# Will this change to a Trainium2 kernel pass its check?

The kernel runs 3 model parts in a row (cnx2, whispe, mpt1b) on the 8 cores of one Trainium2 chip. It is written with Tile and Bass and kept as a source tree under src/, which a build step joins into one file. The check builds it, runs it in the instruction-level simulator with the race detector on, and compares the outputs with a reference. The source before the change passes.

## The change

~~~diff
--- a/src/common/root.py
+++ b/src/common/root.py
@@ -2,7 +2,7 @@
 from concourse.replica_groups import get_cc_xor_peer_info
 from src.common.consts import BF
 PARTS = {"y0": (0, 4, (0, 64)), "y0B": (512, 2, (0, 32)), "y10": (0, 2, (0, 64)), "y11": (256, 2, (32, 96))}
-PLAN = {"land_y10": ("kt", 0, [128, 2, 1024], BF), "land_y11": ("kt", 4096, [128, 2, 1024], BF)}
+PLAN = {"land_y10": ("wa", 0, [128, 2, 1024], BF), "land_y11": ("wa", 4096, [128, 2, 1024], BF)}
 ARRIVALS = tuple(PLAN)
 def few(mask, n):
     bits = [1 << b for b in range(16) if mask >> b & 1][:n]
--- a/src/mpt1b/fold.py
+++ b/src/mpt1b/fold.py
@@ -1,16 +1,18 @@
 from src.common.consts import ALU
-def fold(g, s, n, alone=False, tiles=range(8)):
+def scale(g, s, n, tiles=range(8)):
+    t, L, nc = g.t, g.lanes, g.nc
+    w, cols = t[f"w{n}3"], t["cols3"]
+    marks = {k: L.act.mark(nc.scalar.mul(w[:, k, :], w[:, k, :], cols[:, k:k + 1])) for k in tiles}
+    s.done(marks[tiles[-1]], w, cols)
+    return marks
+def add(g, s, n, marks, tiles):
     t, L, nc = g.t, g.lanes, g.nc
     w, cols = t[f"w{n}3"], t["cols3"]
     for k in tiles:
-        if alone:
-            first = L.dve.mark(nc.vector.tensor_scalar_mul(w[:, k, :], w[:, k, :], cols[:, k:k + 1]))
-        else:
-            first = L.act.mark(nc.scalar.mul(w[:, k, :], w[:, k, :], cols[:, k:k + 1]))
-        L.dve.wait(first)
+        L.dve.wait(marks[k])
         m = L.dve.mark(nc.vector.scalar_tensor_tensor(w[:, k, :], w[:, 8 + k, :], cols[:, 8 + k:9 + k], w[:, k, :], ALU.mult, ALU.add))
     s.done(m, w, cols)
-    if not alone:
-        s.done(first, w, cols)
     return m
+def fold(g, s, n):
+    return add(g, s, n, scale(g, s, n), range(8))
 
--- a/src/schedule.py
+++ b/src/schedule.py
@@ -11,7 +11,7 @@
 from src.common.warm import act_table, warm
 from src.mpt1b import load as load3, mix as mix3, out as out3, qkv as qkv3
 from src.mpt1b.cache import flip
-from src.mpt1b.fold import fold as fold3
+from src.mpt1b import fold as fold3
 from src.mpt1b.scores import scores
 from src.whispe import config as config2, load as load2, mlp, mlp_first
 from src.whispe.attend import Attention
@@ -87,7 +87,7 @@
         down1.down(g, s, 3, only=1, ring="down1 rest")
         for c in range(1, 4):
             flip(g, s, c)
-        fold3(g, s, "q")
+        fold3.fold(g, s, "q")
     st.issue("load.o2", g.wo2, sent=[t["hs2b"]])
     a = g.attention = Attention(g)
     with L.section("whispe.first") as s:
@@ -167,12 +167,13 @@
     with L.section("whispe.owned") as s:
         for c in (4, 5):
             flip(g, s, c, ring="late")
-        fold3(g, s, "k", tiles=range(4))
+        m_k = g.m_k = fold3.scale(g, s, "k")
+        fold3.add(g, s, "k", m_k, range(4))
         mlp_first.owned(g, s, b[0])
     mlp_first.send_owned(g)
     with L.section("whispe.normB") as s:
         m = oproj(g, s, False, b[4])
-        m, _ = pair_norm(g, s, "_B", b[4][:], t["zB"], b[4], [m], keep=t["x2B"])
+        m, _ = pair_norm(g, s, "_B", b[4][:], t["zB"], b[4], [m], keep=t["x2B"], meanwhile=lambda: fold3.add(g, s, "k", m_k, (4, 5)))
         flip(g, s, 6, ring="late", dve_too=False)
         to_mlp = t["zB"], pair_blocks, (b[5], b[6]), [((t["hsBa"], t["hsBb"]), t["cols2"], config2.COL_GM, config2.COL_BM)], ([m], [m])
         to_channels(g, s, *to_mlp, chunks=(0,))
@@ -181,24 +182,22 @@
     for c in "ab":
         g.ex.gather(t["hm" + c][:], t["hsB" + c][:], "R p k c -> S p R k c")
     with L.section("mpt1b.gap") as s:
-        fold3(g, s, "k", tiles=range(4, 8))
         flip(g, s, 7, ring="late", dve_too=False)
         merge(g, s, True, b[0])
-        warm(g, s, 2, b[4], t["wdn2"])
+        warm(g, s, 4, b[4], t["wdn2"])
     st.issue("load.V", load3.out_weights(g) + g.V, sent=[t["hsBa"]])
 def next_token(g):
     t, b, L = g.t, g.banks, g.lanes
     with L.section("mpt1b.queries") as s:
         m = mlp_first.total(g, s)
-        m, _ = pair_norm(g, s, "_3", t["y1A"][:], t["z3"], t["y1A"], [m])
+        m, _ = pair_norm(g, s, "_3", t["y1A"][:], t["z3"], t["y1A"], [m], meanwhile=lambda: fold3.add(g, s, "k", g.m_k, (6, 7)))
         m = qkv3.channels(g, s, b[1:3], [m])
         qkv3.queries(g, s, b[0], m)
     for n in ("y0", "y0B"):
         g.root.collect(n, t[n], 8)
-    with L.section("mpt1b.scores") as s:
-        m_v = fold3(g, s, "v")
+    with L.section("whispe.up") as s:
+        m_v = fold3.fold(g, s, "v")
         mlp.up(g, s, (b[4], b[5], b[7], b[3]))
-        m = scores(g, s, b[1], b[2])
     for c in range(3):
         with L.section(f"whispe.down{c}") as s:
             mlp.down(g, s, c)
@@ -206,6 +205,12 @@
     g.stream.issue("gate.y0", [], sent=[t["yp22"]])
     for n in ("y0", "y0B"):
         g.root.store(n, g.outs[0])
+    with L.section("mpt1b.scores") as s:
+        m = scores(g, s, b[1], b[2])
+    for c in range(2):
+        with L.section(f"whispe.total{c}") as s:
+            mlp.total(g, s, c, b[4])
+        g.root.gather(f"y1{c}", t[f"y1{c}"])
     g.ex.known(*(t[f"V{c}"] for c in range(8)))
     with L.section("mpt1b.mix") as s:
         m = mix3.weights(g, s, b[0], b[2], (*m, qkv3.values(g, s, b[1], m_v)))
@@ -213,10 +218,6 @@
     mix3.send(g)
 def end(g):
     t, b, L = g.t, g.banks, g.lanes
-    for c in range(2):
-        with L.section(f"whispe.total{c}") as s:
-            mlp.total(g, s, c, b[4])
-        g.root.gather(f"y1{c}", t[f"y1{c}"])
     with L.section("mpt1b.project") as s:
         out3.project(g, s, b[0])
     out3.send(g)
~~~

## Review

The change moves land_y10 and land_y11 from kt to wa and reorders the sections in src/schedule.py. In which order does the first part of src/schedule.py lay out sections, banks and streams?

~~~text
$ cat -n src/schedule.py | sed -n '1,80p'
1	from src.cnx2 import down as down1, grn, load as load1, norm as norm1
2	from src.cnx2.conv import conv
3	from src.cnx2.fold import fold
4	from src.cnx2.merge import merge
5	from src.cnx2.up import up
6	from src.common import consts
7	from src.common.consts import ACT
8	from src.common.norm import pair_norm
9	from src.common.order import Ring
10	from src.common.transpose import columns, pair_blocks, to_channels
11	from src.common.warm import act_table, warm
12	from src.mpt1b import load as load3, mix as mix3, out as out3, qkv as qkv3
13	from src.mpt1b.cache import flip
14	from src.mpt1b.fold import fold as fold3
15	from src.mpt1b.scores import scores
16	from src.whispe import config as config2, load as load2, mlp, mlp_first
17	from src.whispe.attend import Attention
18	from src.whispe.oproj import oproj
19	from src.whispe.qkv import qkv
20	def run(g):
21	    b = g.banks
22	    g.rings = {"flip": Ring(*b[3:7]), "late": Ring(b[3], b[7]), "down1": Ring(*b[0:6]), "down1 rest": Ring(b[1], b[2]), "down2": Ring(*(b[i] for i in (4, 5, 7, 0, 3, 6, 2)))}
23	    begin(g)
24	    layer_1(g)
25	    enter_whispe(g)
26	    first_rows(g)
27	    own_rows(g)
28	    next_token(g)
29	    end(g)
30	def begin(g):
31	    nc, t, st = g.nc, g.t, g.stream
32	    st.issue("load.window", load1.window(g))
33	    st.issue("load.vectors1", load1.vectors(g), queue=nc.scalar)
34	    consts.identities(nc, t, g.lanes)
35	    with g.lanes.section("begin.warm") as s:
36	        warm(g, s, 3, g.banks[5], t["brows"], by="ones")
37	    st.issue("load.up1", load1.up_weights(g))
38	    g.K, g.V = load3.cache(g, "K"), load3.cache(g, "V")
39	    g.wo2, g.mlp2, g.w3 = load2.out_weights(g), load2.mlp(g), load3.weights(g)
40	    st.issue("load.down1", load1.down_weights(g) + load2.vectors(g) + load2.bias_rows(g) + load3.vectors(g))
41	def layer_1(g):
42	    t, b, st, L = g.t, g.banks, g.stream, g.lanes
43	    with L.section("cnx2.rows") as s:
44	        act_table(g, ACT.Gelu_apprx_tanh)
45	        norm1.channels(g, s, norm1.norm(g, s, conv(g, s)))
46	    norm1.send(g)
47	    with L.section("cnx2.gap") as s:
48	        warm(g, s, 20, b[7], t["wup1a"])
49	        fold(g, s)
50	        columns(g, s, t["rows2"], config2.N_COLS, b[0], t["cols2"])
51	    st.issue("load.residual", load1.residual(g), queue=g.nc.scalar)
52	    st.issue("load.K0", g.K[:4] + load2.qkv_weights(g), after=[t["h14"]])
53	    consts.selections(g.nc, t, L)
54	    qkv3.slope_bias(g)
55	    with L.section("cnx2.up") as s:
56	        mix3.clear_weights(g, s)
57	        grn.sizes(g, s, b[7], up(g, s))
58	    grn.send(g)
59	    st.issue("load.wq", g.w3[:1] + g.K[4:5])
60	    with L.section("cnx2.gap2") as s:
61	        flip(g, s, 0)
62	        columns(g, s, t["rows3"], 16, b[1], t["cols3"])
63	    for c in range(3):
64	        with L.section(f"cnx2.down{c}") as s:
65	            ready = None
66	            if c == 0:
67	                ready = grn.scale(g, s)
68	                act_table(g, ACT.Exp)
69	            down1.down(g, s, c, ready)
70	        down1.send(g, c)
71	    st.issue("load.K5", g.K[5:6], sent=[t["yp11"]])
72	    with L.section("cnx2.owned") as s:
73	        down1.down(g, s, 3, only=0)
74	        m = merge(g, s, False, b[6])
75	        m, _ = pair_norm(g, s, "_2", b[6][:], t["z2"], b[6], [m], keep=t["y0"])
76	        to_whispe = t["z2"], pair_blocks, (b[7], b[0]), [((t["hs2a"], t["hs2b"]), t["cols2"], config2.COL_GA, config2.COL_BA)], ([m], [m])
77	        to_channels(g, s, *to_whispe, chunks=(0,))
78	    with L.section("cnx2.owned2") as s:
79	        to_channels(g, s, *to_whispe, chunks=(1,))
80	def enter_whispe(g):
~~~

The first part of src/schedule.py is printed. In which order do the sections from line 161 to the end stand, and what does the tail of the kernel do after mpt1b.project?

~~~text
$ cat -n src/schedule.py | sed -n '161,228p'
161	        a.keep(s, 7)
162	    a.send()
163	    down1.send(g, 3)
164	def own_rows(g):
165	    t, b, st, L = g.t, g.banks, g.stream, g.lanes
166	    st.issue("load.wv", g.w3[2:], sent=[t["mixT"]])
167	    with L.section("whispe.owned") as s:
168	        for c in (4, 5):
169	            flip(g, s, c, ring="late")
170	        fold3(g, s, "k", tiles=range(4))
171	        mlp_first.owned(g, s, b[0])
172	    mlp_first.send_owned(g)
173	    with L.section("whispe.normB") as s:
174	        m = oproj(g, s, False, b[4])
175	        m, _ = pair_norm(g, s, "_B", b[4][:], t["zB"], b[4], [m], keep=t["x2B"])
176	        flip(g, s, 6, ring="late", dve_too=False)
177	        to_mlp = t["zB"], pair_blocks, (b[5], b[6]), [((t["hsBa"], t["hsBb"]), t["cols2"], config2.COL_GM, config2.COL_BM)], ([m], [m])
178	        to_channels(g, s, *to_mlp, chunks=(0,))
179	    with L.section("whispe.normB2") as s:
180	        to_channels(g, s, *to_mlp, chunks=(1,))
181	    for c in "ab":
182	        g.ex.gather(t["hm" + c][:], t["hsB" + c][:], "R p k c -> S p R k c")
183	    with L.section("mpt1b.gap") as s:
184	        fold3(g, s, "k", tiles=range(4, 8))
185	        flip(g, s, 7, ring="late", dve_too=False)
186	        merge(g, s, True, b[0])
187	        warm(g, s, 2, b[4], t["wdn2"])
188	    st.issue("load.V", load3.out_weights(g) + g.V, sent=[t["hsBa"]])
189	def next_token(g):
190	    t, b, L = g.t, g.banks, g.lanes
191	    with L.section("mpt1b.queries") as s:
192	        m = mlp_first.total(g, s)
193	        m, _ = pair_norm(g, s, "_3", t["y1A"][:], t["z3"], t["y1A"], [m])
194	        m = qkv3.channels(g, s, b[1:3], [m])
195	        qkv3.queries(g, s, b[0], m)
196	    for n in ("y0", "y0B"):
197	        g.root.collect(n, t[n], 8)
198	    with L.section("mpt1b.scores") as s:
199	        m_v = fold3(g, s, "v")
200	        mlp.up(g, s, (b[4], b[5], b[7], b[3]))
201	        m = scores(g, s, b[1], b[2])
202	    for c in range(3):
203	        with L.section(f"whispe.down{c}") as s:
204	            mlp.down(g, s, c)
205	        mlp.send(g, c)
206	    g.stream.issue("gate.y0", [], sent=[t["yp22"]])
207	    for n in ("y0", "y0B"):
208	        g.root.store(n, g.outs[0])
209	    g.ex.known(*(t[f"V{c}"] for c in range(8)))
210	    with L.section("mpt1b.mix") as s:
211	        m = mix3.weights(g, s, b[0], b[2], (*m, qkv3.values(g, s, b[1], m_v)))
212	        mix3.cache(g, s, b[6], m, lambda: out3.residual(g, s, (b[5], b[7])))
213	    mix3.send(g)
214	def end(g):
215	    t, b, L = g.t, g.banks, g.lanes
216	    for c in range(2):
217	        with L.section(f"whispe.total{c}") as s:
218	            mlp.total(g, s, c, b[4])
219	        g.root.gather(f"y1{c}", t[f"y1{c}"])
220	    with L.section("mpt1b.project") as s:
221	        out3.project(g, s, b[0])
222	    out3.send(g)
223	    g.stream.known(*(t[n] for n in ("wv3", *(f"V{c}" for c in range(8)), "wo3", "rsA", "hma", "hmb", "yr13", "yr20", "yr21", "yr22", "rmix3")))
224	    for c in range(2):
225	        g.root.store_gathered(f"y1{c}", g.outs[1])
226	    with L.section("mpt1b.finish") as s:
227	        out3.finish(g, s)
228	    out3.store(g)
~~~

The change moves the landing tiles in src/common/root.py. Who gathers and stores land_y10 and land_y11?

~~~text
$ cat -n src/common/root.py | sed -n '1,42p'
1	from concourse import mybir
2	from concourse.replica_groups import get_cc_xor_peer_info
3	from src.common.consts import BF
4	PARTS = {"y0": (0, 4, (0, 64)), "y0B": (512, 2, (0, 32)), "y10": (0, 2, (0, 64)), "y11": (256, 2, (32, 96))}
5	PLAN = {"land_y10": ("kt", 0, [128, 2, 1024], BF), "land_y11": ("kt", 4096, [128, 2, 1024], BF)}
6	ARRIVALS = tuple(PLAN)
7	def few(mask, n):
8	    bits = [1 << b for b in range(16) if mask >> b & 1][:n]
9	    assert len(bits) == n, (mask, n)
10	    return sum(bits)
11	class Root:
12	    def __init__(self, g):
13	        self.g = g
14	        self.bufs = {n: g.nc.dram_tensor(f"root_{n}", [128 * PARTS[n][1], 1024], BF) for n in ("y0", "y0B")}
15	    def arrivals(self):
16	        return [b[:, :] for b in self.bufs.values()]
17	    def collect(self, name, src, engines):
18	        cc, sem, buf, (_, tiles, starts) = self.g.ex.cc, self.g.ex.slot(), self.bufs[name], PARTS[name]
19	        places = buf[:, :].rearrange("(t r i) (h c) -> r h t i c", r=8, i=16, h=2)
20	        for arm in self.g.tc.SwitchCoreId([mybir.EngineType.Pool], n=128):
21	            rank = arm.logical % 8
22	            to = get_cc_xor_peer_info(arm.logical, rank, node_id_4=arm.node_id_4)
23	            for h in range(2):
24	                cc.remote_dma(places[rank, h], src[starts[h]:starts[h] + 16 * tiles, :], remote_sem=sem, pid=to.peer_pid, routing_id=to.peer_routing_id, dma_engine_mask=few(to.peer_dma_mask, engines))
25	            if rank == 0:
26	                cc.wait_inc(sem, 16 * engines, acquire=[buf[:, :]])
27	    def store(self, name, out):
28	        first, tiles, _ = PARTS[name]
29	        for _ in self.only():
30	            self.g.nc.sync.dma_start(out=out[first:first + 128 * tiles, :], in_=self.bufs[name][:, :])
31	    def gather(self, name, src):
32	        land, (_, tiles, starts) = self.g.t[f"land_{name}"], PARTS[name]
33	        for h in range(2):
34	            self.g.ex.gather(land[:, :, 512 * h:512 * h + 512], src[starts[h]:starts[h] + 16 * tiles, :], "R (t i) c -> S (R i) t c", sizes={"t": tiles}, final=True)
35	    def only(self):
36	        for arm in self.g.tc.SwitchCoreId([mybir.EngineType.SP], n=128):
37	            if arm.logical % 8 == 0:
38	                yield
39	    def store_gathered(self, name, out):
40	        first, tiles, _ = PARTS[name]
41	        for _ in self.only():
42	            self.g.nc.sync.dma_start(out=out[first:first + 128 * tiles, :].rearrange("(t p) c -> p t c", p=128), in_=self.g.t[f"land_{name}"][:])
~~~

How do the lanes, sections, marks and waits of src/common/order.py order the engines, and what does done record?

~~~text
$ cat -n src/common/order.py | sed -n '1,59p'
1	from contextlib import contextmanager
2	class Lane:
3	    def __init__(self, tc, engine, name):
4	        self.engine, self.sem, self.n, self.base = engine, tc.alloc_semaphore(name), 0, 0
5	    def mark(self, inst):
6	        inst.then_inc(self.sem, 1)
7	        self.n += 1
8	        return self, self.n
9	    def wait(self, *marks):
10	        need = {}
11	        for lane, n in marks:
12	            need[lane] = max(n, need.get(lane, 0))
13	        for lane, n in need.items():
14	            if n > lane.base:
15	                self.engine.wait_ge(lane.sem, n - lane.base)
16	class Ring:
17	    def __init__(self, *slots):
18	        self.slots, self.credits, self.n = slots, [()] * len(slots), 0
19	    def take(self, lane):
20	        at = self.n % len(self.slots)
21	        self.n += 1
22	        lane.wait(*self.credits[at])
23	        return at, self.slots[at]
24	    def give(self, at, *marks):
25	        self.credits[at] = marks
26	class Section:
27	    def __init__(self, settled):
28	        self.table, self.tail, self.settled, self.read = {}, [], settled, {}
29	    def done(self, mark, *tensors):
30	        lane, n = mark
31	        self.read.update({id(t): t for t in tensors if id(t) in self.settled})
32	        tensors = [t for t in tensors if id(t) not in self.settled]
33	        if tensors:
34	            self.table.setdefault((lane.sem, n - lane.base), []).extend(t[:] for t in tensors)
35	    def last(self, lane, *tensors):
36	        self.tail.append((lane, tensors))
37	class Lanes:
38	    def __init__(self, tc):
39	        nc = tc.nc
40	        self.tc = tc
41	        self.pe, self.act, self.dve, self.pool = (
42	            Lane(tc, e, n) for e, n in ((nc.tensor, "pe"), (nc.scalar, "act"), (nc.vector, "dve"), (nc.gpsimd, "pool")))
43	        self.all = (self.pe, self.act, self.dve, self.pool)
44	        self.settled = set()
45	    def settle(self, *tensors):
46	        self.settled |= {id(t) for t in tensors}
47	    @contextmanager
48	    def section(self, name):
49	        s = Section(self.settled)
50	        with self.tc.tile_critical(name=name, done=s.table):
51	            yield s
52	            for lane, tensors in s.tail:
53	                s.done((lane, lane.n), *tensors)
54	            used = [lane for lane in self.all if lane.n > lane.base]
55	            for lane in used:
56	                s.table.setdefault((lane.sem, lane.n - lane.base), [])
57	            s.table.setdefault((used[0].sem, 1), []).extend(t[:] for t in s.read.values())
58	        for lane in self.all:
59	            lane.base = lane.n
~~~

The lines showed a Lane.wait that skips marks at or below the lane base, and banks passed by hand in src/schedule.py. Which tiles does each plan place in wa, at which offset and shape?

~~~text
$ grep -rnE '"(wa|kt|ks)"|ARRIVALS|PLAN' src
src/mpt1b/plan.py:3:PLAN = {
src/mpt1b/plan.py:4:    **{f"K{c}": ("ks", 4096 * c, [128, PER, 2, 128], BF) for c in range(CHUNKS)},
src/mpt1b/plan.py:5:    **{f"V{c}": ("ks", 4096 * c, [128, PER, 2, 128], BF) for c in range(CHUNKS)},
src/mpt1b/plan.py:6:    **{f"KT{c}": ("kt", 4096 * c, [128, PER, 2, 2, 64], BF) for c in range(CHUNKS)},
src/mpt1b/plan.py:7:    "wq3": ("wa", 0, [128, 16, 256], BF), "wk3": ("wa", 8192, [128, 16, 256], BF), "wv3": ("d", 0, [128, 16, 256], BF),
src/mpt1b/plan.py:18:ARRIVALS = ("rmix3", "ry2")
src/main.py:27:        for plan in (consts.PLAN, plan1.PLAN, plan2.PLAN, plan3.PLAN, root.PLAN):
src/main.py:35:        arrivals = [t[n][:] for n in plan1.ARRIVALS + plan2.ARRIVALS + plan3.ARRIVALS + root.ARRIVALS] + g.root.arrivals()
src/cnx2/plan.py:3:PLAN = {
src/cnx2/plan.py:4:    "wup1a": ("wa", 0, [128, 4, 512], BF), "wup1b": ("wa", 4096, [128, 4, 512], BF), "wdn1": ("wa", 8192, [128, 4, 1024], BF),
src/cnx2/plan.py:20:ARRIVALS = (*(f"h1{c}" for c in range(OWN // ROWS)), "allp1", "yr10", "yr11", "yr12", "yr13")
src/common/arena.py:6:    ("wa", 16384),
src/common/arena.py:8:    ("ks", 32768),
src/common/arena.py:9:    ("kt", 32768),
src/common/root.py:5:PLAN = {"land_y10": ("kt", 0, [128, 2, 1024], BF), "land_y11": ("kt", 4096, [128, 2, 1024], BF)}
src/common/root.py:6:ARRIVALS = tuple(PLAN)
src/common/consts.py:10:PLAN = {
src/whispe/plan.py:4:PLAN = {
src/whispe/plan.py:27:ARRIVALS = ("h2a", "h2b", "hma", "hmb", "yA", "rmixA", "rmix", "rypAa", "rypAb", "rsA", "yr20", "yr21", "yr22")
~~~

The lines showed mlp.up called with banks b[4], b[5], b[7] and b[3], mlp.total with b[4], and mlp.down and mlp.send without a bank. Which tiles and PSUM banks does src/whispe/mlp.py read and write in each?

~~~text
$ cat -n src/whispe/mlp.py | sed -n '1,46p'
1	from src.common.consts import ACT, ALU
2	from src.common.partials import add_terms, tile_sums
3	from src.common.warm import act_table
4	from src.whispe.config import CHUNKS, COL_UP, ROW_DOWN, tile_of
5	def up_term(g, m, kk, bank):
6	    t = g.t
7	    return g.nc.tensor.matmul(bank[:], t["wup2"][:, tile_of(kk), 128 * m:128 * m + 128], t["hm" + "ab"[kk // 4]][:, :, kk % 4, :], start=(kk == 0), stop=(kk == 7))
8	def up(g, s, banks):
9	    for m, bank in enumerate(banks):
10	        for kk in range(4):
11	            up_term(g, m, kk, bank)
12	    for m, bank in enumerate(banks):
13	        for kk in range(4, 8):
14	            mm = up_term(g, m, kk, bank)
15	        gelu(g, s, m, bank, g.lanes.pe.mark(mm))
16	    act_table(g, ACT.Exp)
17	def gelu(g, s, m, bank, mm):
18	    t, L, nc = g.t, g.lanes, g.nc
19	    s.done(mm, t["wup2"], t["hma"], t["hmb"], bank)
20	    L.act.wait(mm)
21	    out, src = t["hid2"][:, m, :].rearrange("p (m r i) -> p r m i", r=8, i=16), bank[:].rearrange("p (r m i) -> p r m i", r=8, i=16)
22	    m_a = L.act.mark(nc.scalar.activation(out, src, ACT.Gelu_apprx_tanh, bias=t["cols2"][:, COL_UP + m:COL_UP + m + 1]))
23	    s.done(m_a, t["hid2"], t["cols2"], bank)
24	def down(g, s, c, *after):
25	    t = g.t
26	    g.lanes.pe.wait(*after)
27	    for n, tile in enumerate(CHUNKS[c]):
28	        m = tile_sums(g, s, lambda k: t["hid2"][:, k, tile * 128:(tile + 1) * 128], t["wdn2"], g.rings["down2"], (t[f"yp2{c}"], n))
29	    s.done(m, t["hid2"], t["wdn2"])
30	def send(g, c):
31	    t = g.t
32	    g.ex.scatter(t[f"yr2{c}"][:], t[f"yp2{c}"][:], "R (S i) t c -> S (R i) t c", sizes={"i": 16})
33	def total(g, s, half, bank):
34	    t, L, nc = g.t, g.lanes, g.nc
35	    rows = slice(32 * half, 32 * half + 32)
36	    places = [slice(64 * h + 32 * half, 64 * h + 32 * half + 32) for h in range(2)]
37	    bias = (lambda h: t["pick"][:, ROW_DOWN, :32], lambda h, cols: t["brows"][:, cols])
38	    if half == 0:
39	        add_terms(g, s, bank, [slice(64 * h + 32, 64 * h + 64) for h in range(2)], [bias], [t["pick"], t["brows"]])
40	    terms, arrived = [bias], []
41	    for c in ((0,), (1, 2))[half]:
42	        arrived.append(t[f"yr2{c}"])
43	        for n, tile in enumerate(CHUNKS[c]):
44	            terms.append((lambda h, k=tile: t["sel"][:, k, rows], lambda h, cols, a=arrived[-1], n=n: a[:, n, cols]))
45	    L.dve.wait(add_terms(g, s, bank, places, terms, [t["pick"], t["brows"], t["sel"], *arrived]))
46	    s.done(L.dve.mark(nc.vector.tensor_tensor(t[f"y1{half}"][:], bank[:], t["x2B"][:], ALU.add)), t[f"y1{half}"], t["x2B"], bank)
~~~

The lines showed scores called with b[1] and b[2] and its marks handed on to mix3.weights. Which engines, waits and marks does src/mpt1b/scores.py use, and what does it return?

~~~text
$ cat -n src/mpt1b/scores.py | sed -n '1,31p'
1	from src.common import softmax
2	from src.common.consts import ALU
3	from src.mpt1b.config import PAST, PER, SCALE
4	def scores(g, s, b_s, b_t):
5	    t, L, nc = g.t, g.lanes, g.nc
6	    pe, act, dve, pool = L.all
7	    S, T, P, D, mx, sm = (t[n] for n in ("S3", "T3", "P3", "D3", "mxT", "smT"))
8	    caches = [t[f"KT{c}"] for c in range(8)]
9	    for h in range(2):
10	        for b in range(64):
11	            c = h * 64 + b
12	            m = nc.tensor.matmul(b_s[:, c:c + 1], caches[b // PER][:, b % PER, h, :, :].rearrange("p q s -> p (q s)"), t["qT3"][:, c:c + 1], start=True, stop=True)
13	    dve.wait(pe.mark(m))
14	    for h in range(2):
15	        c = slice(h * 64, h * 64 + 64)
16	        m = dve.mark(nc.vector.tensor_scalar(S[:, c], b_s[:, c], SCALE, t["bias3"][:, h:h + 1], ALU.mult, ALU.add))
17	    s.done(m, S, b_s, t["bias3"])
18	    nc.tensor.matmul(b_t[:, PAST:PAST + 1], t["prod3"][:], t["ones32"][:, 0:1], start=True, stop=True)
19	    pe.wait(m)
20	    m = pe.mark(nc.tensor.transpose(b_t[:, :PAST], S[:], t["ident32"][:]))
21	    s.done(m, *caches, t["qT3"], t["prod3"], t["ones32"], t["ident32"], S, b_s, b_t)
22	    m = softmax.largest(g, mx, b_t[:, :PAST + 1], m)
23	    s.done(m, mx, b_t)
24	    m = softmax.exponentials(g, T, b_t[:, :PAST + 1], mx, sm, m)
25	    s.done(m, T, mx, sm, b_t)
26	    softmax.inverse(g, sm, m)
27	    m_w = dve.mark(nc.vector.tensor_scalar_mul(P[:], T[:, :PAST], sm[:, 0:1]))
28	    m_d = dve.mark(nc.vector.tensor_scalar(D[:], t["ident"][:], T[:, PAST:PAST + 1], sm[:, 0:1], ALU.mult, ALU.mult))
29	    s.done(m_w, P)
30	    s.done(m_d, D, T, sm, t["ident"])
31	    return m_w, m_d
~~~

The change calls pair_norm with a meanwhile argument in src/schedule.py. Where does src/common/norm.py call meanwhile, and what does it return when it is given?

~~~text
$ cat -n src/common/norm.py | sed -n '1,35p'
1	from src.common.consts import ALU
2	EPS = 1e-5
3	def stats_plan(names, region, at):
4	    plan = {}
5	    for n in names:
6	        plan["st" + n], plan["mv" + n], plan["rs" + n] = (region, at, [128, 2, 6]), (region, at + 64, [128, 2]), (region, at + 96, [128, 1])
7	        at += 128
8	    return plan
9	def inverse_root(g, s, rs, var, after):
10	    L, nc = g.lanes, g.nc
11	    L.pool.wait(after)
12	    m = L.pool.mark(nc.gpsimd.tensor_tensor(rs[:], var, g.t["power"][:rs.shape[0], 0:1], ALU.pow))
13	    s.last(L.pool, rs, g.t["power"])
14	    return m
15	def pair_norm(g, s, key, src, z, src_tensor, after=(), keep=None, meanwhile=None):
16	    t, L, nc = g.t, g.lanes, g.nc
17	    act, dve = L.act, L.dve
18	    st, mv, rs = (t[n + key] for n in ("st", "mv", "rs"))
19	    dve.wait(*after)
20	    m = dve.mark(nc.vector.bn_stats(st[:, 0, :], src))
21	    dve.wait(m)
22	    nc.vector.tensor_tensor(st[0:64, 1, :], st[64:128, 0, :], t["eps"][64:128, :], ALU.add)
23	    dve.wait(dve.mark(nc.vector.tensor_tensor(st[64:128, 1, :], st[0:64, 0, :], t["eps"][0:64, :], ALU.add)))
24	    m_k = ()
25	    if keep is not None:
26	        act.wait(m)
27	        m_k = (act.mark(nc.scalar.copy(keep[:], src)),)
28	        s.done(m_k[0], keep, src_tensor)
29	    m_r = inverse_root(g, s, rs, mv[:, 1:2], dve.mark(nc.vector.bn_aggr(mv[:], st[:])))
30	    if meanwhile:
31	        meanwhile()
32	    dve.wait(m_r, *m_k)
33	    m = dve.mark(nc.vector.tensor_scalar(z[:], src if keep is None else keep[:], mv[:, 0:1], rs[:, 0:1], ALU.subtract, ALU.mult))
34	    s.done(m, st, mv, rs, z, src_tensor, t["eps"], *([keep] if m_k else []))
35	    return m, m_k
~~~

The lines showed qkv3.values, queries and channels called around the fold. Which waits does src/mpt1b/qkv.py place on the folded weights and marks?

~~~text
$ cat -n src/mpt1b/qkv.py | sed -n '1,51p'
1	from src.common.consts import ALU, BF
2	from src.common.transpose import pair_blocks
3	from src.mpt1b.config import SCALE
4	from src.whispe.config import tile_of
5	def slope_bias(g):
6	    t = g.t
7	    for q in range(2):
8	        g.nc.gpsimd.iota(t["dist3"][64 * q:64 * q + 64, :], pattern=[[0, 1]], base=q - 128, channel_multiplier=2, allow_small_or_imprecise_dtypes=True)
9	    g.nc.vector.tensor_scalar_mul(t["bias3"][:], t["slope3"][:], t["dist3"][:, 0:1])
10	    g.lanes.settle(t["bias3"])
11	def channels(g, s, banks, after):
12	    t, L, nc = g.t, g.lanes, g.nc
13	    marks = []
14	    L.pe.wait(*after)
15	    for c, (lane, copy) in enumerate(((L.dve, nc.vector.tensor_copy), (L.act, nc.scalar.copy))):
16	        ps, out = banks[c][:].bitcast(BF), t["h3" + "ab"[c]]
17	        for at, pieces in pair_blocks(c)[1]:
18	            off = pieces[0][0]
19	            m = nc.tensor.transpose(ps[:, off:off + 128], t["z3"][:, at:at + 128], t["ident"][:])
20	        lane.wait(L.pe.mark(m))
21	        marks.append(lane.mark(copy(out[:].rearrange("p k q -> p (k q)"), ps[:, :256])))
22	        s.done(marks[c], out, banks[c])
23	    s.last(L.pe, t["z3"], t["ident"], *banks)
24	    return marks
25	def project(g, out, n, h):
26	    for kk in range(8):
27	        src = g.t["h3" + "ab"[kk // 4]][:, kk % 4, :]
28	        m = g.nc.tensor.matmul(out, g.t[f"w{n}3"][:, tile_of(kk), 128 * h:128 * h + 128], src, start=(kk == 0), stop=(kk == 7))
29	    return m
30	def queries(g, s, bank, after):
31	    t, L, nc = g.t, g.lanes, g.nc
32	    L.pe.wait(*after)
33	    for i, n in enumerate("qk"):
34	        for h in range(2):
35	            m = project(g, bank[:, (2 * i + h) * 64:(2 * i + h) * 64 + 64], n, h)
36	    L.dve.wait(L.pe.mark(m))
37	    L.dve.wait(L.dve.mark(nc.vector.tensor_copy(t["qT3"][:], bank[:, 0:128])))
38	    m = L.dve.mark(nc.vector.scalar_tensor_tensor(t["prod3"][:], bank[:, 128:256], SCALE, t["qT3"][:], ALU.mult, ALU.mult))
39	    s.done(m, t["qT3"], t["prod3"], bank)
40	    s.last(L.pe, *(t[n] for n in ("wq3", "wk3", "h3a", "h3b")), bank)
41	def values(g, s, bank, after):
42	    t, L, nc = g.t, g.lanes, g.nc
43	    L.pe.wait(after)
44	    for h in range(2):
45	        m = project(g, bank[:, 64 * h:64 * h + 64], "v", h)
46	    m = L.pe.mark(m)
47	    s.done(m, t["wv3"], t["h3a"], t["h3b"], bank)
48	    L.act.wait(m)
49	    m = L.act.mark(nc.scalar.copy(t["vT3"][:], bank[:, 0:128]))
50	    s.done(m, t["vT3"], bank)
51	    return m
~~~

The lines showed land_y10 and land_y11 on wq3's 8192 bytes in wa, and among the hazards are peers landing on wq3 before queries ends, b[2] shared with the down2 ring, and the order of the wk3 adds. The section method of Lanes in src/common/order.py opens tile_critical with a done table. Where do the pages define tile_critical, so that its treatment of repeated tensors in that table can be read?

~~~text
$ grep -rnE 'tile_critical|manual_schedule|acquire_for_writing|block_collective' docs
(library or docs, not printed)
~~~

The grep pointed to the Tile page. How does Tile order sections that hand over tensors through a done table, and when does a body start?

~~~text
$ cat -n docs/trainium-docs/programming-models/02-tile.md | sed -n '116,192p'
(library or docs, not printed)
~~~

The down2 ring and total rest on src/common/partials.py. Does tile_sums list each bank in the done table, and what do add_terms and its start flags require of b[4]?

~~~text
$ cat -n src/common/partials.py | sed -n '1,22p'
1	def tile_sums(g, s, lhs, w, ring, out):
2	    L, nc = g.lanes, g.nc
3	    for h, (lane, copy) in enumerate(((L.dve, nc.vector.tensor_copy), (L.act, nc.scalar.copy))):
4	        cols = slice(512 * h, 512 * h + 512)
5	        at, bank = ring.take(L.pe)
6	        for m in range(4):
7	            mm = nc.tensor.matmul(bank[:], lhs(m), w[:, m, cols], start=(m == 0), stop=(m == 3))
8	        mm = L.pe.mark(mm)
9	        lane.wait(mm)
10	        m = lane.mark(copy(out[0][:, out[1], cols], bank[:]))
11	        ring.give(at, m)
12	        s.done(mm, bank)
13	        s.done(m, bank, out[0])
14	    return mm
15	def add_terms(g, s, bank, places, terms, tensors):
16	    L, nc = g.lanes, g.nc
17	    for n, (lhs, rhs) in enumerate(terms):
18	        for h, rows in enumerate(places):
19	            m = nc.tensor.matmul(bank[rows, :], lhs(h), rhs(h, slice(512 * h, 512 * h + 512)), start=(n == 0), stop=(n == len(terms) - 1))
20	    m = L.pe.mark(m)
21	    s.done(m, bank, *tensors)
22	    return m
~~~

The hazards close on wa landings, PSUM handovers and wk3 order. Does the changed kernel pass the check?

## Verdict

1. The change moves land_y10 and land_y11 onto wq3 (wa, 0 to 8191; wk3 starts at 8192), runs scores and total earlier or later, and splits the k fold.
2. Landing: locally Tile orders the aliases; queries lists wq3 on PE (qkv.py line 40). Between cores, a peer gathers y10 after total 0 has read yr20. This core sends yp20 only after its down 0 matmuls, which follow queries on PE. y11 likewise needs yr21 and yr22. Closed.
3. wk3: scale lists ACT's last mark and add lists DVE's mark. Lane.wait skips old marks, but by the Tile page later code that depends on a section's use of a listed tile waits for its value, and a tile listed under several keys counts as finished once all of them are reached. The adds of tiles 6 and 7 stand before the z3 mark on the same DVE lane, and channels makes PE wait for that mark before queries. Closed.
4. PSUM: tile_sums, add_terms and scores list their banks; total 0 and total 1 stay adjacent on b[4]. Closed.
5. Open, low weight: the build step's resolution of fold3.add and wait limits at the new aliases. The landing weighed most and is ordered.

Forecast: passes.

## The check

~~~text
tile_stack_cnx2_whispe_mpt1b.py: 40 modules, 1420 lines
Relative error of output 0 in the simulator: 2.859e-03
Relative error of output 1 in the simulator: 4.533e-03
Relative error of output 2 in the simulator: 5.919e-03
1 passed
~~~

## What the pass rests on

The check passed, with relative errors of 2.859e-03, 4.533e-03 and 5.919e-03. The wk3 handover between sections rests on the listing in src/mpt1b/fold.py, whose changed text is now in src/. Which whole lines of that file hold the listing of ACT's last scale?

~~~text
$ cat -n src/mpt1b/fold.py | sed -n '1,18p'
1	from src.common.consts import ALU
2	def scale(g, s, n, tiles=range(8)):
3	    t, L, nc = g.t, g.lanes, g.nc
4	    w, cols = t[f"w{n}3"], t["cols3"]
5	    marks = {k: L.act.mark(nc.scalar.mul(w[:, k, :], w[:, k, :], cols[:, k:k + 1])) for k in tiles}
6	    s.done(marks[tiles[-1]], w, cols)
7	    return marks
8	def add(g, s, n, marks, tiles):
9	    t, L, nc = g.t, g.lanes, g.nc
10	    w, cols = t[f"w{n}3"], t["cols3"]
11	    for k in tiles:
12	        L.dve.wait(marks[k])
13	        m = L.dve.mark(nc.vector.scalar_tensor_tensor(w[:, k, :], w[:, 8 + k, :], cols[:, 8 + k:9 + k], w[:, k, :], ALU.mult, ALU.add))
14	    s.done(m, w, cols)
15	    return m
16	def fold(g, s, n):
17	    return add(g, s, n, scale(g, s, n), range(8))
~~~

The passing run did not show which engines run between the scale in whispe.owned and the adds of tiles 4 and 5 in whispe.normB. Does src/whispe/oproj.py put ACT ahead of pair_norm, so that DVE would learn of ACT's scale another way?

~~~text
$ cat -n src/whispe/oproj.py | sed -n '1,13p'
1	from src.common.partials import add_terms
2	from src.whispe.config import ROW_O
3	def oproj(g, s, first, bank):
4	    t = g.t
5	    mix, res = (t["rmixA"], t["yA"]) if first else (t["rmix"], t["y0"])
6	    terms = [(lambda h: t["pick"][:, ROW_O, :], lambda h, cols: t["brows"][:, cols])]
7	    if first:
8	        terms.append((lambda h: t["ident"][:, :64], lambda h, cols: res[:, h, :]))
9	    else:
10	        terms.append((lambda h: t["ident"][:, 64 * h:64 * h + 64], lambda h, cols: res[:]))
11	    for k in range(8):
12	        terms.append((lambda h, k=k: mix[:, k, :], lambda h, cols, k=k: t["wo2" + "ab"[k // 4]][:, k % 4, cols]))
13	    return add_terms(g, s, bank, (slice(0, 64), slice(64, 128)), terms, [mix, res] + [t[n] for n in ("wo2a", "wo2b", "ident", "pick", "brows")])
~~~

The passing run did not show how the flips of src/mpt1b/cache.py share ACT and DVE. In whispe.owned they stand before the k scale; do lines 1 to 19 give DVE any wait on ACT that would follow the scale?

~~~text
$ cat -n src/mpt1b/cache.py | sed -n '1,19p'
1	from src.common.consts import BF
2	from src.mpt1b.config import PER
3	def flip(g, s, c, ring="flip", dve_too=True):
4	    t, L, nc = g.t, g.lanes, g.nc
5	    pe, act, dve, pool = L.all
6	    K, KT, n = t[f"K{c}"], t[f"KT{c}"], PER // 2
7	    for half in range(2):
8	        lane, copy = (dve, nc.vector.tensor_copy) if dve_too and half == 0 else (act, nc.scalar.copy)
9	        at, bank = g.rings[ring].take(pe)
10	        ps = bank[:].bitcast(BF)
11	        blocks = ps.rearrange("p (b h q s) -> p b q h s", h=2, q=2, s=64)
12	        for i in range(2 * n):
13	            m = nc.tensor.transpose(blocks[:, i // 2, i % 2, :, :], K[:, half * n + i // 2, i % 2, :], t["ident"][:])
14	        m = pe.mark(m)
15	        s.done(m, K, t["ident"], bank)
16	        lane.wait(m)
17	        m = lane.mark(copy(KT[:, half * n:half * n + n, :, :, :].rearrange("p b h q s -> p (b h q s)"), ps))
18	        g.rings[ring].give(at, m)
19	        s.done(m, KT, bank)
~~~

The lines showed line 6 of src/mpt1b/fold.py listing ACT's last scale, an oproj with matmuls on PE, and owned's flips traced before the scale, so the printed lines show no other wait of DVE behind ACT's scale of tiles 4 and 5 ahead of their adds. Does the check report a failure once that listing alone is gone?

Line 6 of src/mpt1b/fold.py lists wk3 as finished only when ACT's last scale mark is reached. The adds of tiles 4 and 5 stand in whispe.normB, where Lane.wait skips the old ACT marks, so that listing orders them behind ACT's writes. Without it, wk3 counts as finished at DVE's add of tile 3, which waits for ACT's mark of tile 3. ACT's scale of tiles 4 and 5 and DVE's read and overwrite of them should then be unordered, a data race.

~~~diff
--- a/src/mpt1b/fold.py
+++ b/src/mpt1b/fold.py
@@ -3,7 +3,6 @@
     t, L, nc = g.t, g.lanes, g.nc
     w, cols = t[f"w{n}3"], t["cols3"]
     marks = {k: L.act.mark(nc.scalar.mul(w[:, k, :], w[:, k, :], cols[:, k:k + 1])) for k in tiles}
-    s.done(marks[tiles[-1]], w, cols)
     return marks
 def add(g, s, n, marks, tiles):
     t, L, nc = g.t, g.lanes, g.nc
~~~

Data race: the build likely succeeds, and the simulator's race detector likely stops with RaceCondition on wk3, between the ACT multiply at line 5 and the DVE scalar_tensor_tensor of src/mpt1b/fold.py in whispe.normB.

~~~text
tile_stack_cnx2_whispe_mpt1b.py: 40 modules, 1419 lines
E   concourse.bass_interp.WorkerRaceCondition: Worker process crashed during simulation: 2 (exit code 1), 3 (exit code 1), 4 (exit code 1), 5 (exit code 1), 6 (exit code 1), 7 (exit code 1), 8 (exit code 1)
E   Worker 2 raised bass_rust.RaceCondition: Single-core race (core 1)
E   READ(timed_kernel/wk3_255) without proper synchronization with prior op WRITE(timed_kernel/wk3_255) which is Activation instruction #117, but this READ is only synchronized with Activation instructions through #116.
E   Prior Instruction I-2025 : ACT Activation out=[dt.bfloat16@timed_kernel/wk3_255_set+1024:[[4096, 128], [1, 256]]] in=[dt.bfloat16@timed_kernel/wk3_255_set+1024:[[4096, 128], [1, 256]], 0, dt.float32@timed_kernel/cols3_107_set+4:[[16, 128], [1, 1]], 0] func=ActivationFunctionType.Identity  update:S[act]++1 layer=timed_kernel
E   Current Instruction I-2090 : DVE TensorScalarPtr out=[dt.bfloat16@timed_kernel/wk3_255_set+1024:[[4096, 128], [1, 256]]] in=[dt.bfloat16@timed_kernel/wk3_255_set+3072:[[4096, 128], [1, 256]], dt.float32@timed_kernel/cols3_107_set+12:[[16, 128], [1, 1]], dt.bfloat16@timed_kernel/wk3_255_set+1024:[[4096, 128], [1, 256]]] op0=AluOpType.mult reverse0=False op1=AluOpType.add reverse1=False apply_transpose=False is_tensor_scalar_addr=False is_scalar_tensor_tensor=True is_tensor_tensor_scan=False negate_second_output=False  update:S[dve]++1 layer=timed_kernel
E   Prior WRITE AP: PhysicalAccessPattern(ap=[[4096, 128], [1, 256]], offset=1024, dtype=dt.bfloat16, dynamic_ap_info=None, memref='timed_kernel/wk3_255', memsetref='timed_kernel/wk3_255_set', shape_register=None, bass_ap=None)
E   Current READ AP: PhysicalAccessPattern(ap=[[4096, 128], [1, 256]], offset=1024, dtype=dt.bfloat16, dynamic_ap_info=None, memref='timed_kernel/wk3_255', memsetref='timed_kernel/wk3_255_set', shape_register=None, bass_ap=None)
E   Shadow view of prior WRITE:1423
E   Shadow view of current READ:1423
E   Prior Instruction Traceback:
E     File "test_sim_stack_cnx2_whispe_mpt1b.py", line 1161, in test_tile_stack_cnx2_whispe_mpt1b
E       _rtest()
E     File "test_sim_stack_cnx2_whispe_mpt1b.py", line 867, in test_tile_stack_cnx2_whispe_mpt1b
E       _ret = tile_stack_cnx2_whispe_mpt1b_kernel(tc, ins, outs)
E     File "src/main.py:37, in tile_stack_cnx2_whispe_mpt1b_kernel
E       schedule__run(g)
E     File "src/schedule.py:27, in schedule__run
E       schedule__own_rows(g)
E     File "src/schedule.py:170, in schedule__own_rows
E       m_k = g.m_k = mpt1b_fold__scale(g, s, "k")
E     File "src/mpt1b/fold.py:5, in mpt1b_fold__scale
E       marks = {k: L.act.mark(nc.scalar.mul(w[:, k, :], w[:, k, :], cols[:, k:k + 1])) for k in tiles}
E   Current Instruction Traceback:
E     File "test_sim_stack_cnx2_whispe_mpt1b.py", line 1161, in test_tile_stack_cnx2_whispe_mpt1b
E       _rtest()
E     File "test_sim_stack_cnx2_whispe_mpt1b.py", line 867, in test_tile_stack_cnx2_whispe_mpt1b
E       _ret = tile_stack_cnx2_whispe_mpt1b_kernel(tc, ins, outs)
E     File "src/main.py:37, in tile_stack_cnx2_whispe_mpt1b_kernel
E       schedule__run(g)
E     File "src/schedule.py:27, in schedule__run
E       schedule__own_rows(g)
E     File "src/schedule.py:176, in schedule__own_rows
E       m, _ = common_norm__pair_norm(g, s, "_B", b[4][:], t["zB"], b[4], [m], keep=t["x2B"], meanwhile=lambda: mpt1b_fold__add(g, s, "k", m_k, (4, 5)))
E     File "src/common/norm.py:31, in common_norm__pair_norm
E       meanwhile()
E     File "src/schedule.py:176, in <lambda>
E       m, _ = common_norm__pair_norm(g, s, "_B", b[4][:], t["zB"], b[4], [m], keep=t["x2B"], meanwhile=lambda: mpt1b_fold__add(g, s, "k", m_k, (4, 5)))
E     File "src/mpt1b/fold.py:12, in mpt1b_fold__add
E       m = L.dve.mark(nc.vector.scalar_tensor_tensor(w[:, k, :], w[:, 8 + k, :], cols[:, 8 + k:9 + k], w[:, k, :], common_consts__ALU.mult, common_consts__ALU.add))
E   caused by RuntimeError: in instruction I-2090: OpDebugInfo(OpDebugInfoData { op_name: None, tensorizer_id: None, filename: Some("tile_stack_cnx2_whispe_mpt1b.py"), lineno: Some(915), bass_funcname: Some("mpt1b_fold__add"), kernel_name: Some("test_tile_stack_cnx2_whispe_mpt1b:timed_kernel"), 
E   (The other workers' errors are in this exception's `raised`, and on stderr.)
1 failed
~~~

## Why

In src/mpt1b/fold.py, scale marks eight ACT multiplies of wk3 in whispe.owned and lists wk3 at the last mark; add lists it at DVE's mark. The adds of tiles 4 and 5 run in whispe.normB, where Lane.wait in src/common/order.py skips marks at or below the lane's base, so the listing orders them behind ACT's scales. With line 6 removed, the check raised RaceCondition on core 1: DVE's read of wk3 at offset 1024, tile 4, was synchronized with ACT only through instruction 116, and the write was 117. The runs do not isolate the landings on wq3 in wa, the moved scores and totals, or the adds of tiles 5 to 7.

In both passing versions, whispe.owned listed wk3 at ACT's last scale there and DVE's last add; with DVE's add alone listed, a later section's add raced.

Read before the verdict: src/schedule.py:1-80, src/schedule.py:161-228, src/common/root.py:1-42, src/common/order.py:1-59, src/whispe/mlp.py:1-46, src/mpt1b/scores.py:1-31, src/common/norm.py:1-35, src/mpt1b/qkv.py:1-51, docs/trainium-docs/programming-models/02-tile.md:116-192, src/common/partials.py:1-22.
